# Will this change to a Trainium2 kernel pass its check?

The kernel runs 3 model parts in a row (tinystar, lstm, stablelm) on the 8 cores of one Trainium2 chip. It is written with Tile and Bass and kept as a source tree under src/, which a build step joins into one file. The check builds it, runs it in the instruction-level simulator with the race detector on, and compares the outputs with a reference. The source before the change passes.

## The change

~~~diff
--- a/src/duet.py
+++ b/src/duet.py
@@ -32,7 +32,7 @@
             s.done(s.pe, self.c.ident)
         return piece
     def by_step(self, n):
-        return lambda s: s.give(("inputs", n // 2), s.dve, cell.by_step(s, s.dve, self.ls, n // 2, n % 2))
+        return lambda s: s.give(("inputs", n // 2, n % 2), s.dve, cell.by_step(s, s.dve, self.ls, n // 2, n % 2))
     def own_inputs(self, i):
         def piece(s):
             s.sp.wait(s.dve, s.dve.n)
@@ -65,14 +65,13 @@
     def spread(self, g):
         return lambda s: self.decode.spread(s, g)
     def pieces(self):
-        low, high = (0, 1), (2, 3)
+        one = lambda n: self.drive(n // 2, range(4), (n % 2,))
         return (
-            (self.second_drive, self.by_step(2), self.by_step(3), self.own_inputs(0), self.turn(2), self.late(3), self.drive(1, low), self.turn(2)),
-            (self.drive(1, high), self.by_step(4), self.by_step(5), self.own_inputs(1), self.columns, self.late(3), self.drive(2, low)),
-            (self.product(0), self.drive(2, (2,)), self.first_rows, self.by_step(6), self.by_step(7), self.turn(2), self.late(3),
-             self.drive(2, (3,)), self.turned_rows(0), self.turn(3), self.warm(4)),
-            (self.drive(3, (0, 1, 2)), self.turn(1), self.statistics, self.late(3), self.own_inputs(2)),
-            (self.drive(3, (3,)), self.turn(3), self.late(3), self.own_inputs(3), self.own_columns, self.qkv(0), self.turn(1), self.warm(2)),
+            (self.second_drive, self.by_step(2), self.by_step(3), self.own_inputs(0), self.turn(2), self.late(3), one(2), self.turn(2)),
+            (one(3), self.by_step(4), self.columns, self.turn(1), self.late(3), self.own_inputs(1), one(4)),
+            (self.product(0), self.by_step(5), self.first_rows, self.turn(2), self.late(3), one(5), self.turned_rows(0), self.turn(2), self.warm(4)),
+            (self.statistics, self.by_step(6), self.late(3), self.own_inputs(2), one(6)),
+            (self.by_step(7), self.turn(3), self.late(3), self.own_inputs(3), self.own_columns, self.qkv(0), one(7), self.turn(2)),
             (self.turn(4), self.late(4), self.qkv(1), self.turn(1), self.rotate, self.turn(1), self.warm(4)),
             (self.product(1), self.queries, self.decode.prepare, self.late(4), self.turn(4), self.scores(0), self.turned_rows(1), self.rows(0)),
             (self.late(4), self.product(2), self.exp, self.turn(4), self.scores(1), self.weigh(0), self.scores(2), self.rows(1), self.weigh(1),
@@ -83,7 +82,7 @@
         inputs = lambda n: lambda: start.send_inputs(ls, self.exchange, n)
         rows = lambda i: lambda: self.outputs.rows(self.exchange, ls, i)
         tokens = lambda: self.outputs.tokens(self.exchange, ls)
-        return ((inputs(4), inputs(5)), (inputs(6), inputs(7)), (lambda: gather(sl.x[:], ls.first[:]),), (), (rows(0),), (), (rows(1),),
+        return ((inputs(4),), (inputs(5), inputs(6)), (lambda: gather(sl.x[:], ls.first[:]), inputs(7)), (), (rows(0),), (), (rows(1),),
                 (rows(2), tokens))
     def run(self, outputs):
         self.outputs = outputs
@@ -98,16 +97,15 @@
             self.stream.pump(s, 2)
             self.keys.turn(s, 4)
         for n, (pieces, sends) in enumerate(zip(self.pieces(), self.sends())):
-            steps.run(lanes, arena, c, ls, n, self.exchange, pieces, sends)
+            steps.run(lanes, arena, c, ls, n, self.exchange, pieces, sends, n < 2)
             if n == 3:
                 norm.power(lanes, c, sl, self.exchange.cc.last_trigger)
                 with Section(lanes, "centre") as s:
                     heads.turned(s, arena, c, sl)
         self.mix()
+        outputs.rows(self.exchange, ls, 3)
         for half in range(2):
             self.exchange.gather(sl.mixall[half][:].rearrange("p r u b -> p r (u b)"), sl.mixt[half][:].rearrange("p u b -> p (u b)"))
-            if half == 0:
-                outputs.rows(self.exchange, ls, 3)
         outputs.store_tokens()
         for i in range(4):
             outputs.store_rows(i)
--- a/src/lstm/cell.py
+++ b/src/lstm/cell.py
@@ -16,12 +16,12 @@
     return n
 def drive(s, arena, c, p, i, quarters, steps=(0, 1)):
     nc = s.lanes.nc
-    s.claim(s.pe, ("inputs", i), ("gates", i % 2))
+    s.claim(s.pe, *(("inputs", i, t) for t in steps), ("gates", i % 2))
     for q in quarters:
         for t in steps:
             out = gate(arena, i, t, q)
             for k in range(FT):
-                nc.tensor.matmul(out, lhsT=p.w_in[:, k, q * P:(q + 1) * P], rhs=p.xs[i][:, t, k, :], start=i > 0 and q == IN and k == 0, stop=False,
+                nc.tensor.matmul(out, lhsT=p.w_in[:, k, q * P:(q + 1) * P], rhs=p.xs[i][:, t, k, :], start=i > 0 and t == 0 and q in (IN, OUT) and k == 0, stop=False,
                                  skip_group_check=True)
             last = nc.tensor.matmul(out, lhsT=p.b_in[:, q * P:(q + 1) * P], rhs=c.ones[:, 0:SEQS], start=False, stop=False, skip_group_check=True)
     s.pe.mark(last)
--- a/src/lstm/steps.py
+++ b/src/lstm/steps.py
@@ -1,6 +1,6 @@
 from src.common.order import Section
 from src.lstm import cell
-def run(lanes, arena, c, p, n, exchange, pieces, after):
+def run(lanes, arena, c, p, n, exchange, pieces, after, hold):
     i, t = divmod(n, 2)
     with Section(lanes, f"step{n}") as s:
         s.early(s.pe, arena.pairs[i % 2])
@@ -22,7 +22,7 @@
         s.sp.wait(s.pe, first)
         for piece in pieces:
             piece(s)
-    exchange.gather(p.state[i][:, t], p.send[t][:])
+    exchange.gather(p.state[i][:, t], p.send[t][:], hold=hold)
     for piece in after:
         piece()
 
~~~

## Review

The diff rewrites the piece schedule in src/duet.py, splits the inputs key by step, changes which matmul carries start, and passes hold to gather. How do by_step, second_drive, own_inputs, late and turn in src/duet.py claim and give their tiles?

~~~text
$ cat -n src/duet.py | sed -n '1,80p'
1	from src.common import norm
2	from src.common.order import Section
3	from src.common.types import Act
4	from src.common.warm import warm
5	from src.lstm import cell, project, start, steps
6	from src.lstm.config import EARLY
7	from src.stablelm import attend, heads, load, output
8	class Duet:
9	    def __init__(self, lanes, arena, c, ls, sl, keys, stream, exchange, ins, vectors):
10	        self.lanes, self.arena, self.c, self.ls, self.sl, self.stream, self.exchange = lanes, arena, c, ls, sl, stream, exchange
11	        self.keys, self.decode = keys, attend.Decode(lanes.nc, arena, c, sl)
12	        self.own, self.vectors, self.ins = lanes.dma(), vectors, ins
13	    def turn(self, n):
14	        return lambda s: self.keys.turn(s, n)
15	    def pump(self, n):
16	        return lambda s: self.stream.pump(s, n)
17	    def late(self, n):
18	        def piece(s):
19	            s.sp.wait(s.dve, s.dve.n)
20	            self.stream.pump(s, n)
21	        return piece
22	    def drive(self, i, quarters, step=(0, 1)):
23	        return lambda s: cell.drive(s, self.arena, self.c, self.ls, i, quarters, step)
24	    def second_drive(self, s):
25	        s.pe.wait(s.dve, s.dve.n)
26	        self.drive(0, range(4), (1,))(s)
27	    def columns(self, s):
28	        load.columns(s, self.arena, self.c, self.sl, 4)
29	    def warm(self, n):
30	        def piece(s):
31	            warm(s, self.arena, 5, self.c.ident[:], self.ls.w_back[:, 0, :], n)
32	            s.done(s.pe, self.c.ident)
33	        return piece
34	    def by_step(self, n):
35	        return lambda s: s.give(("inputs", n // 2), s.dve, cell.by_step(s, s.dve, self.ls, n // 2, n % 2))
36	    def own_inputs(self, i):
37	        def piece(s):
38	            s.sp.wait(s.dve, s.dve.n)
39	            project.own_columns(s, self.c, self.ls, i, self.own)
40	        return piece
41	    def product(self, i):
42	        return lambda s: project.product(s, self.arena, self.c, self.ls, i, 7)
43	    def turned_rows(self, i):
44	        return lambda s: project.turned(s, self.arena, self.c, self.ls, i, 7)
45	    def first_rows(self, s):
46	        project.first_rows(s, self.arena, self.c, self.ls, 6)
47	    def statistics(self, s):
48	        heads.statistics(s, self.sl)
49	    def own_columns(self, s):
50	        load.own_input(s, self.c, self.sl, self.own)
51	    def qkv(self, part):
52	        return lambda s: heads.project(s, self.arena, self.c, self.sl, part)
53	    def rotate(self, s):
54	        heads.rotate(s, self.sl)
55	    def queries(self, s):
56	        heads.spread(s, self.arena, self.c, self.sl, self.decode)
57	    def scores(self, g):
58	        return lambda s: self.decode.scores(s, g)
59	    def rows(self, *groups):
60	        return lambda s: self.decode.rows(s, *groups)
61	    def exp(self, s):
62	        self.c.table(s, Act.Exp)
63	    def weigh(self, g):
64	        return lambda s: self.decode.weigh(s, g)
65	    def spread(self, g):
66	        return lambda s: self.decode.spread(s, g)
67	    def pieces(self):
68	        low, high = (0, 1), (2, 3)
69	        return (
70	            (self.second_drive, self.by_step(2), self.by_step(3), self.own_inputs(0), self.turn(2), self.late(3), self.drive(1, low), self.turn(2)),
71	            (self.drive(1, high), self.by_step(4), self.by_step(5), self.own_inputs(1), self.columns, self.late(3), self.drive(2, low)),
72	            (self.product(0), self.drive(2, (2,)), self.first_rows, self.by_step(6), self.by_step(7), self.turn(2), self.late(3),
73	             self.drive(2, (3,)), self.turned_rows(0), self.turn(3), self.warm(4)),
74	            (self.drive(3, (0, 1, 2)), self.turn(1), self.statistics, self.late(3), self.own_inputs(2)),
75	            (self.drive(3, (3,)), self.turn(3), self.late(3), self.own_inputs(3), self.own_columns, self.qkv(0), self.turn(1), self.warm(2)),
76	            (self.turn(4), self.late(4), self.qkv(1), self.turn(1), self.rotate, self.turn(1), self.warm(4)),
77	            (self.product(1), self.queries, self.decode.prepare, self.late(4), self.turn(4), self.scores(0), self.turned_rows(1), self.rows(0)),
78	            (self.late(4), self.product(2), self.exp, self.turn(4), self.scores(1), self.weigh(0), self.scores(2), self.rows(1), self.weigh(1),
79	             self.turned_rows(2), self.scores(3), self.rows(2, 3), self.spread(0), self.spread(1)),
80	        )
~~~

The lines show piece lists of steps 0 to 7 and that by_step gives an inputs key of one index, which the diff splits by step; the start before step 0 lies past line 80. From the diff's second file: how does gate place a step and quarter, and what do drive and by_step claim, start and write?

~~~text
$ cat -n src/lstm/cell.py | sed -n '1,80p'
1	from src.common import moves
2	from src.common.types import P, Act, Alu
3	from src.lstm.config import CELL, FORGET, FT, IN, KT, OUT, SEQS
4	def gate(arena, i, t, q, n=1):
5	    bank = t if q < OUT else 1 - t
6	    return arena.bank(2 * (i % 2) + bank)[:, q * SEQS:(q + n) * SEQS]
7	def fold(s, p):
8	    both = p.w_in[:, 0:2, :]
9	    s.dve.mark(s.lanes.nc.vector.tensor_tensor(both, both, p.w_in[:, FT:KT, :], Alu.add))
10	    s.hand(s.dve, p.w_in)
11	def by_step(s, lane, p, i, t):
12	    src = p.xt[2 * i + t]
13	    view = src[:].rearrange("p r (f b) -> p f b r", f=FT)
14	    n = moves.copy(s, lane, p.xs[i][:, t].rearrange("p f (b r) -> p f b r", r=8), view)
15	    s.done(lane, p.xs[i], src)
16	    return n
17	def drive(s, arena, c, p, i, quarters, steps=(0, 1)):
18	    nc = s.lanes.nc
19	    s.claim(s.pe, ("inputs", i), ("gates", i % 2))
20	    for q in quarters:
21	        for t in steps:
22	            out = gate(arena, i, t, q)
23	            for k in range(FT):
24	                nc.tensor.matmul(out, lhsT=p.w_in[:, k, q * P:(q + 1) * P], rhs=p.xs[i][:, t, k, :], start=i > 0 and q == IN and k == 0, stop=False,
25	                                 skip_group_check=True)
26	            last = nc.tensor.matmul(out, lhsT=p.b_in[:, q * P:(q + 1) * P], rhs=c.ones[:, 0:SEQS], start=False, stop=False, skip_group_check=True)
27	    s.pe.mark(last)
28	    s.done(s.pe, p.w_in, p.b_in, p.xs[i], c.ones, arena.pairs[i % 2])
29	def back(s, arena, p, i, t, state):
30	    nc, counts = s.lanes.nc, []
31	    for q in range(4):
32	        for k in range(KT):
33	            last = nc.tensor.matmul(gate(arena, i, t, q), lhsT=p.w_back[:, k, q * P:(q + 1) * P], rhs=state[:, k, :],
34	                                    start=i + t == 0 and q in (IN, OUT) and k == 0, stop=k == KT - 1, skip_group_check=True)
35	            if (q, k) in ((IN, 0), (CELL, KT - 1), (OUT, KT - 1)):
36	                counts.append(s.pe.mark(last))
37	    s.done(s.pe, p.w_back, arena.pairs[i % 2])
38	    s.give(p.w_back.name, s.pe)
39	    return counts
40	def advance(s, arena, p, i, t, most, ready):
41	    nc = s.lanes.nc
42	    old, new = p.cell[t], p.cell[1 - t]
43	    flat = p.gate[:].rearrange("p q b -> p (q b)")
44	    s.act.wait(s.pe, most)
45	    sig = s.act.mark(nc.scalar.activation(flat[:, 0:CELL * SEQS], gate(arena, i, t, IN, 2), Act.Sigmoid))
46	    tan = s.act.mark(nc.scalar.activation(p.gate[:, CELL, :], gate(arena, i, t, CELL), Act.Tanh))
47	    s.dve.wait(s.act, sig)
48	    s.dve.mark(nc.vector.tensor_tensor(p.prod[:, 1, :], p.gate[:, FORGET, :], old[:], Alu.mult))
49	    s.dve.wait(s.act, tan)
50	    s.dve.mark(nc.vector.tensor_tensor(p.prod[:, 0, :], p.gate[:, IN, :], p.gate[:, CELL, :], Alu.mult))
51	    s.dve.wait_self()
52	    n = s.dve.mark(nc.vector.tensor_tensor(new[:], p.prod[:, 0, :], p.prod[:, 1, :], Alu.add))
53	    s.act.wait(s.pe, ready)
54	    out = s.act.mark(nc.scalar.activation(p.gate[:, OUT, :], gate(arena, i, t, OUT), Act.Sigmoid))
55	    s.give(("gates", i % 2), s.act, out)
56	    s.done(s.act, arena.pairs[i % 2])
57	    s.act.wait(s.dve, n)
58	    n = s.act.mark(nc.scalar.activation(p.prod[:, 0, :], new[:], Act.Tanh))
59	    s.dve.wait(s.act, n)
60	    s.hand(s.act, p.gate, p.prod, new)
61	    s.dve.mark(nc.vector.tensor_tensor(p.send[t][:], p.gate[:, OUT, :], p.prod[:, 0, :], Alu.mult))
62	    s.hand(s.dve, p.send[t])
63	    s.hand(s.dve, p.gate, p.prod, *p.cell, skip=1)
~~~

From the hunk of src/lstm/steps.py: in which order do the step's matmuls, gate reads, the gives of the gates key and the pieces stand, and where is the gather issued relative to them?

~~~text
$ cat -n src/lstm/steps.py | sed -n '1,40p'
1	from src.common.order import Section
2	from src.lstm import cell
3	def run(lanes, arena, c, p, n, exchange, pieces, after):
4	    i, t = divmod(n, 2)
5	    with Section(lanes, f"step{n}") as s:
6	        s.early(s.pe, arena.pairs[i % 2])
7	        if n == 0:
8	            state = p.h0t
9	            cell.back(s, arena, p, 0, 0, state)
10	            ready, _ = (cell.by_step(s, s.dve, p, 0, k) for k in range(2))
11	            s.pe.wait(s.dve, ready)
12	            cell.drive(s, arena, c, p, 0, (0, 1, 2), (0,))
13	            first = most = s.pe.n
14	            cell.drive(s, arena, c, p, 0, (3,), (0,))
15	            ready = s.pe.n
16	            s.done(s.pe, state)
17	        else:
18	            state = p.state[(n - 1) // 2]
19	            first, most, ready = cell.back(s, arena, p, i, t, state[:, (n - 1) % 2])
20	            s.hand(s.pe, state)
21	        cell.advance(s, arena, p, i, t, most, ready)
22	        s.sp.wait(s.pe, first)
23	        for piece in pieces:
24	            piece(s)
25	    exchange.gather(p.state[i][:, t], p.send[t][:])
26	    for piece in after:
27	        piece()
~~~

cell.py lines 4 to 28 and 55 show that banks are t or 1 - t of a pair, that ACT gives the gates key at OUT, and steps.py shows advance before pieces. From claim, give, done and hand there: how does src/common/order.py resolve a key, a missing key and a repeated give?

~~~text
$ cat -n src/common/order.py | sed -n '1,80p'
1	class Lane:
2	    def __init__(self, engine, sem):
3	        self.engine, self.sem, self.n, self.seen = engine, sem, 0, {}
4	    def mark(self, inst, by=1):
5	        inst.then_inc(self.sem, by)
6	        self.n += by
7	        return self.n
8	    def wait(self, other, n):
9	        if n > self.seen.get(other, 0):
10	            self.engine.wait_ge(other.sem, n)
11	            self.seen[other] = n
12	    def wait_self(self):
13	        self.wait(self, self.n)
14	class Lanes:
15	    def __init__(self, tc, dmas):
16	        nc = tc.nc
17	        self.tc, self.nc = tc, nc
18	        self.spare = [tc.alloc_semaphore(f"dma{i}") for i in range(dmas)]
19	        self.pe = Lane(nc.tensor, tc.alloc_semaphore("lane_pe"))
20	        self.act = Lane(nc.scalar, tc.alloc_semaphore("lane_act"))
21	        self.dve = Lane(nc.vector, tc.alloc_semaphore("lane_dve"))
22	        self.pool = Lane(nc.gpsimd, tc.alloc_semaphore("lane_pool"))
23	        self.sp = Lane(nc.sync, None)
24	        self.dmas = []
25	    def dma(self):
26	        lane = Lane(None, self.spare.pop(0))
27	        self.dmas.append(lane)
28	        return lane
29	class Section:
30	    def __init__(self, lanes, name):
31	        self.lanes, self.name, self.keys, self.credits, self.arrivals = lanes, name, {}, {}, {}
32	        self.ends, self.hands, self.banks = {}, [], {}
33	        self.pe, self.act, self.dve, self.pool, self.sp = lanes.pe, lanes.act, lanes.dve, lanes.pool, lanes.sp
34	    def _all(self):
35	        return [self.pe, self.act, self.dve, self.pool, self.sp, *self.lanes.dmas]
36	    def __enter__(self):
37	        for lane in self._all():
38	            lane.n, lane.seen = 0, {}
39	        self.guard = self.lanes.tc.tile_critical(name=self.name, done=self.keys)
40	        self.guard.__enter__()
41	        return self
42	    def done(self, lane, *tensors):
43	        self.banks.update({(lane, t.name): (lane.n, t) for t in tensors if t.name.startswith("banks")})
44	        self.ends.setdefault(lane, {}).update((t.name, t) for t in tensors if not t.name.startswith("banks"))
45	    def hand(self, lane, *tensors, skip=0):
46	        self.hands.append((lane, lane.n + skip, tensors))
47	    def early(self, lane, *tensors):
48	        lane.engine.clobber_nop([lane.engine.lower_ap(t[:]) for t in tensors])
49	    def give(self, what, lane, n=None):
50	        self.credits.setdefault(what, []).append((lane, lane.n if n is None else n))
51	    def claim(self, lane, *what):
52	        for one in what:
53	            for other, n in self.credits.pop(one, ()):
54	                lane.wait(other, n)
55	    def arrived(self, lane, tensor):
56	        for dma, n in self.arrivals.get(tensor.name, ()):
57	            lane.wait(dma, n)
58	    def load(self, lane, out, in_, *tensors, engine=None, run=None):
59	        cap = {"max_dma_last_dim": run} if run else {}
60	        n = lane.mark((engine or self.lanes.nc.sync).dma_start(out=out, in_=in_, **cap), 16)
61	        if tensors:
62	            self.done(lane, *tensors)
63	        return n
64	    def __exit__(self, *args):
65	        if args[0] is None:
66	            for (lane, _), (n, bank) in self.banks.items():
67	                self.keys.setdefault((lane.sem, n), []).append(bank[:])
68	            for lane, n, tensors in self.hands:
69	                self.keys.setdefault((lane.sem, min(n, lane.n)), []).extend(t[:] for t in tensors)
70	            for lane in self._all():
71	                if lane.n:
72	                    self.keys.setdefault((lane.sem, lane.n), []).extend(t[:] for t in self.ends.get(lane, {}).values())
73	        return self.guard.__exit__(*args)
~~~

Beside order.py, the diff passes hold to exchange.gather and reorders the gathers. Where in src are gather, hold, the inputs key, xt, xs and send_inputs defined, placed and used?

~~~text
$ grep -rnE 'def gather|hold|"inputs"|\bxt\b|\bxs\b|send_inputs|def trigger|last_trigger' src
src/duet.py:35:        return lambda s: s.give(("inputs", n // 2), s.dve, cell.by_step(s, s.dve, self.ls, n // 2, n % 2))
src/duet.py:83:        inputs = lambda n: lambda: start.send_inputs(ls, self.exchange, n)
src/duet.py:92:            start.send_inputs(ls, self.exchange, n, hold=n == 1)
src/duet.py:103:                norm.power(lanes, c, sl, self.exchange.cc.last_trigger)
src/schedule.py:43:    buffers = [*(t[:] for t in (*ts.kvall, *ls.xt, *ls.state, sl.x, *sl.mixall, *sl.y2all)), *outputs.buffers()]
src/common/exchange.py:16:    def gather(self, every, mine, pattern="R p f -> S p R f", hold=False):
src/common/exchange.py:20:        self.cc.wait_inc(sem, inc, acquire=[every], block_collective=hold)
src/lstm/start.py:17:def send_inputs(p, exchange, n, hold=False):
src/lstm/start.py:18:    exchange.gather(p.xt[n][:], p.xsend[:, n].rearrange("p f b -> p (f b)"), hold=hold)
src/lstm/project.py:6:    src = p.xs[i][:, :, bass.ds(c.pid % FT, 1), :].rearrange("p t f b -> p t (f b)")
src/lstm/project.py:7:    s.load(lane, p.xown[:, 2 * i:2 * i + 2, :], src, p.xown, p.xs[i])
src/lstm/cell.py:12:    src = p.xt[2 * i + t]
src/lstm/cell.py:14:    n = moves.copy(s, lane, p.xs[i][:, t].rearrange("p f (b r) -> p f b r", r=8), view)
src/lstm/cell.py:15:    s.done(lane, p.xs[i], src)
src/lstm/cell.py:19:    s.claim(s.pe, ("inputs", i), ("gates", i % 2))
src/lstm/cell.py:24:                nc.tensor.matmul(out, lhsT=p.w_in[:, k, q * P:(q + 1) * P], rhs=p.xs[i][:, t, k, :], start=i > 0 and q == IN and k == 0, stop=False,
src/lstm/cell.py:28:    s.done(s.pe, p.w_in, p.b_in, p.xs[i], c.ones, arena.pairs[i % 2])
src/lstm/plan.py:6:        self.xt = [early.take(f"ls_xt{n}", [P, 8, FT * PER], BF16) for n in range(STEPS)]
src/lstm/plan.py:10:        self.xs = [act.take(f"ls_xs{i}", [P, 2, FT, SEQS], BF16) for i in range(4)]
~~~

order.py lines 49 to 54 show that give appends to a list per key and claim pops all of it; a missing key adds no wait. The grep put xt at src/lstm/plan.py:6 and xs at line 10, and by_step now reads xt[5] to xt[7] later. Which regions do early and act take from?

~~~text
$ cat -n src/lstm/plan.py | sed -n '1,45p'
1	from src.common.types import BF16, F32, P
2	from src.lstm.config import FT, HID, KT, PER, SEQS, STEPS
3	class Plan:
4	    def __init__(self, arena):
5	        early = arena.region("act", skip=3072)
6	        self.xt = [early.take(f"ls_xt{n}", [P, 8, FT * PER], BF16) for n in range(STEPS)]
7	        act = arena.region("act", skip=12 * 1024)
8	        self.state = [act.take(f"ls_state{i}", [P, 2, KT, SEQS], BF16) for i in range(4)]
9	        self.h0t = act.take("ls_h0t", [P, KT, SEQS], BF16)
10	        self.xs = [act.take(f"ls_xs{i}", [P, 2, FT, SEQS], BF16) for i in range(4)]
11	        self.xown = act.take("ls_xown", [P, STEPS, SEQS], BF16)
12	        self.send = [act.take(f"ls_send{i}", [P, SEQS], BF16) for i in range(2)]
13	        self.cell = [act.take(f"ls_cell{i}", [P, SEQS], F32) for i in range(2)]
14	        self.gate = act.take("ls_gate", [P, 4, SEQS], F32)
15	        self.prod = act.take("ls_prod", [P, 2, SEQS], F32)
16	        self.xsend = act.take("ls_xsend", [P, STEPS, FT, PER], BF16)
17	        self.yt = act.take("ls_yt", [P, 2, SEQS], BF16)
18	        self.y1 = [act.take(f"ls_y1{i}", [SEQS, 2, P], BF16) for i in range(4)]
19	        self.y0 = arena.region("act", skip=46080).take("y0", [P, FT * P], BF16)
20	        const = arena.region("const", skip=11 * 1024)
21	        self.w_own = const.take("ls_w_own", [P, KT, P], BF16)
22	        self.b_in = const.take("ls_b_in", [1, 4 * P], BF16)
23	        self.b_own = const.take("ls_b_own", [P, 1], F32)
24	        raw = arena.region("raw")
25	        self.w_in = raw.take("ls_w_in", [P, KT, 4 * P], BF16)
26	        self.w_back = raw.take("ls_w_back", [P, KT, 4 * P], BF16)
27	        self.h0 = [arena.region("ring", skip=(8 + 9 * i) * 1024).take(f"ls_h0{i}", [SEQS, HID // 2], BF16) for i in range(2)]
28	        late = arena.region("ring", skip=62 * 1024)
29	        self.c0 = late.take("ls_c0", [SEQS, P], BF16)
30	        self.b_row = late.take("ls_b_row", [1, P], BF16)
31	        self.first = late.take("ls_first", [P, P], BF16)
~~~

plan.py places xt in early, and the diff keeps xt[5] to xt[7] in use until steps 2, 3 and 4. Which tiles are taken from the same bytes as early or act, and which file builds them?

~~~text
$ grep -rnE 'early|\bact\b ?=|Region|def take|\.take\(|def turn|def pump|\.bank\(|pairs' src
src/duet.py:13:    def turn(self, n):
src/duet.py:15:    def pump(self, n):
src/duet.py:43:    def turned_rows(self, i):
src/duet.py:131:            d.take(s, 0)
src/duet.py:132:            d.take(s, 1)
src/duet.py:140:            d.take(s, 2)
src/duet.py:141:            d.take(s, 3)
src/tinystar/start.py:26:    s.done(s.act, p.maskt, arena.pairs[3])
src/tinystar/start.py:27:    s.done(s.pe, arena.pairs[3])
src/tinystar/start.py:30:    gap = arena.region("act", skip=36 * 1024).take("gap", [P, 2 * P], F32)
src/tinystar/start.py:43:        s.done(s.pe, arena.pairs[2], c.ident)
src/tinystar/start.py:44:        s.done(s.dve, arena.pairs[2])
src/tinystar/start.py:58:        s.done(s.pe, arena.pairs[2], c.ident)
src/tinystar/start.py:59:        s.done(s.dve, arena.pairs[2])
src/tinystar/project.py:24:    out = arena.bank(0)[:, 0:P]
src/tinystar/project.py:29:    s.done(s.dve, arena.pairs[0])
src/tinystar/project.py:30:    s.done(s.pe, p.wkv[l], arena.pairs[0])
src/tinystar/project.py:34:        out = arena.bank(2 + n)[:, 0:P]
src/tinystar/project.py:47:            s.done(lane, arena.pairs[1 + n // 2])
src/tinystar/project.py:50:    s.done(s.pe, p.ht, *arena.pairs[1:])
src/tinystar/project.py:61:        counts = queries(s, arena, p, l, p.slots.take(), tiles)
src/tinystar/plan.py:6:        act = arena.region("act")
src/tinystar/plan.py:7:        self.x = [act.take(f"ts_x{h}", [P, part.stop - part.start], F32) for h, part in enumerate(PARTS)]
src/tinystar/plan.py:8:        self.kvall = [act.take("ts_kvall0", [P, 8, P], BF16)]
src/tinystar/plan.py:9:        self.wkv = [act.take("ts_wkv0", [P, KT, P], BF16)]
src/tinystar/plan.py:10:        act = arena.region("act", skip=12 * 1024)
src/tinystar/plan.py:11:        self.kvall.append(act.take("ts_kvall1", [P, 8, P], BF16))
src/tinystar/plan.py:12:        self.wkv.append(act.take("ts_wkv1", [P, KT, P], BF16))
src/tinystar/plan.py:13:        self.xn = act.take("ts_xn", [P, D], BF16)
src/tinystar/plan.py:14:        self.ht = act.take("ts_ht", [P, KT, P], BF16)
src/tinystar/plan.py:15:        self.qt = act.take("ts_qt", [P, GROUPS, 512], BF16)
src/tinystar/plan.py:16:        self.kt = act.take("ts_kt", [P, JT, P], BF16)
src/tinystar/plan.py:17:        self.kv = act.take("ts_kv", [P, P], BF16)
src/tinystar/plan.py:18:        self.vrow = act.take("ts_vrow", [P, JT, P], BF16)
src/tinystar/plan.py:19:        self.vt = act.take("ts_vt", [P, JT, E + 2], BF16)
src/tinystar/plan.py:20:        self.st = act.take("ts_st", [P, 2, 6], F32)
src/tinystar/plan.py:21:        self.mv = act.take("ts_mv", [P, 2], F32)
src/tinystar/plan.py:22:        self.rstd = act.take("ts_rstd", [P, 1], F32)
src/tinystar/plan.py:23:        self.top = act.take("ts_top", [P, 12], BF16)
src/tinystar/plan.py:24:        self.pt = [act.take(f"ts_pt{i}", [P, 512], BF16) for i in range(4)]
(210 lines in all)
~~~

plan.py lines 5 to 12 put xt in act from 3072 and state and xs from 12 KB; tinystar/plan.py takes act at 0 and 12 KB. Open so far: who else lies below 12 KB while xt[5] to xt[7] wait, and which banks the reordered turn, columns and product use. Which regions and sizes, and bank uses, are printed in src?

~~~text
$ grep -rnE 'arena\.region\(|^(FT|KT|PER|SEQS|STEPS|EARLY|IN|FORGET|CELL|OUT|IN, .*|HID|FT, .*) ?=|def (turn|pump|columns|bank|region|fill|statistics)\b|act\.take\("?sl|arena, [4-7]|^    def (take|load)' src
src/duet.py:13:    def turn(self, n):
src/duet.py:15:    def pump(self, n):
src/duet.py:27:    def columns(self, s):
src/duet.py:31:            warm(s, self.arena, 5, self.c.ident[:], self.ls.w_back[:, 0, :], n)
src/duet.py:47:    def statistics(self, s):
src/tinystar/config.py:3:KT = D // 128
src/tinystar/start.py:30:    gap = arena.region("act", skip=36 * 1024).take("gap", [P, 2 * P], F32)
src/tinystar/plan.py:6:        act = arena.region("act")
src/tinystar/plan.py:10:        act = arena.region("act", skip=12 * 1024)
src/tinystar/plan.py:29:        self.tokens = arena.region("act", skip=37 * 1024).take("ts_tokens", [P, D], BF16)
src/tinystar/plan.py:30:        const = arena.region("const", skip=2048)
src/tinystar/plan.py:32:        late = arena.region("act", skip=43904)
src/tinystar/plan.py:40:        ring = arena.region("ring")
src/tinystar/attend.py:66:    def turn(self, g, unit):
src/tinystar/attend.py:138:        warm(s, arena, 4, c.ident[:], p.qt[:, 0, :], 2)
src/common/norm.py:20:def turn(s, c, bank, ps, tiles, ready):
src/common/moves.py:2:def turn(s, c, out, tiles, rows=slice(0, P)):
src/common/arena.py:15:    def take(self, name, shape, dtype):
src/common/arena.py:31:    def region(self, name, skip=0):
src/common/arena.py:34:    def bank(self, i, n=1):
src/common/stream.py:15:    def load(self, view):
src/common/stream.py:23:    def take(self):
src/common/stream.py:33:    def pump(self, s, n=1):
src/common/order.py:58:    def load(self, lane, out, in_, *tensors, engine=None, run=None):
src/common/consts.py:7:        region = arena.region("const")
src/common/consts.py:31:    def load_core(self, s):
src/lstm/config.py:2:KT = HID // 128
src/lstm/config.py:3:FT = 6
src/lstm/config.py:5:IN, FORGET, CELL, OUT = range(4)
src/lstm/config.py:6:EARLY = 4
src/lstm/plan.py:5:        early = arena.region("act", skip=3072)
src/lstm/plan.py:7:        act = arena.region("act", skip=12 * 1024)
src/lstm/plan.py:19:        self.y0 = arena.region("act", skip=46080).take("y0", [P, FT * P], BF16)
src/lstm/plan.py:20:        const = arena.region("const", skip=11 * 1024)
src/lstm/plan.py:24:        raw = arena.region("raw")
src/lstm/plan.py:27:        self.h0 = [arena.region("ring", skip=(8 + 9 * i) * 1024).take(f"ls_h0{i}", [SEQS, HID // 2], BF16) for i in range(2)]
src/lstm/plan.py:28:        late = arena.region("ring", skip=62 * 1024)
src/stablelm/config.py:3:KT = D // 128
src/stablelm/plan.py:7:        const = arena.region("const", skip=14 * KB + 512)
src/stablelm/plan.py:16:        self.w = [arena.region("ring", skip=skip * KB).take(f"sl_w{n}", [P, KT, OWN], BF16) for n, skip in (("q", 0), ("k", 9), ("v", 54))]
(57 lines in all)
~~~

The grep gave no full answer on bank numbers; its printed lines show the stablelm plan with const and ring regions and stop at line 16 of that file, so tiles of stablelm may lie under xt. From src/stablelm/plan.py: which tiles of the sl plan lie in act, at which offsets, and could they meet xt[5] to xt[7] in steps 2 to 4?

~~~text
$ cat -n src/stablelm/plan.py | sed -n '1,75p'
1	from src.common.types import BF16, F32, P
2	from src.stablelm.config import BATCH, CHUNK, GROUPS, HALF, HEADS, KT, OWN, PER, ROT, RUN
3	KB = 1024
4	VALUES = (("ring", 18 * KB), ("ring", 27 * KB), ("ring", 36 * KB), ("ring", 45 * KB), ("raw", 0), ("ring", 0), ("keys", 0), ("keys", 8 * KB))
5	class Plan:
6	    def __init__(self, arena):
7	        const = arena.region("const", skip=14 * KB + 512)
8	        self.rows = const.take("sl_rows", [2 * KT, P], BF16)
9	        self.vec = const.take("sl_vec", [P, 2 * KT], F32)
10	        self.bias = const.take("sl_bias", [1, 3 * OWN], BF16)
11	        self.cs16 = const.take("sl_cs16", [P, 4, ROT], BF16)
12	        self.cs = const.take("sl_cs", [P, 4, ROT], F32)
13	        self.stack = const.take("sl_stack", [P, OWN // HEADS], BF16)
14	        self.place = const.take("sl_place", [P, PER], F32)
15	        self.quarter = const.take("sl_quarter", [P, GROUPS], F32)
16	        self.w = [arena.region("ring", skip=skip * KB).take(f"sl_w{n}", [P, KT, OWN], BF16) for n, skip in (("q", 0), ("k", 9), ("v", 54))]
17	        self.w_o = arena.region("ring", skip=9 * KB).take("sl_w_o", [P, KT, OWN], BF16)
18	        keys = arena.region("keys")
19	        self.keys = [keys.take(f"sl_k{i}", [P, CHUNK, P, 2], BF16) for i in range(BATCH // CHUNK)]
20	        keys = arena.region("keys", skip=P)
21	        self.raw = [keys.take(f"sl_raw{i}", [P, CHUNK, RUN], BF16) for i in range(BATCH // CHUNK)]
22	        places = [(name, skip + at) for name, skip in VALUES for at in (0, 4 * KB)]
23	        self.values = [arena.region(name, skip=skip).take(f"sl_v{i}", [P, CHUNK, RUN], BF16) for i, (name, skip) in enumerate(places)]
24	        early = arena.region("act")
25	        self.x = early.take("sl_x", [P, 8, P], BF16)
26	        self.xown = early.take("sl_xown", [P, OWN], BF16)
27	        self.st = early.take("sl_st", [P, 2, 6], F32)
28	        self.mv = early.take("sl_mv", [P, 2], F32)
29	        self.rstd = early.take("sl_rstd", [P, 1], F32)
30	        self.stat = early.take("sl_stat", [P, 8, GROUPS], F32)
31	        early = arena.region("act", skip=3 * KB)
32	        self.qkv = early.take("sl_qkv", [P, 3 * OWN], F32)
33	        self.rot = early.take("sl_rot", [P, 2, 8 * 2 * ROT], F32)
34	        self.qd = early.take("sl_qd", [P, OWN], BF16)
35	        self.qx = early.take("sl_qx", [P, 2, HEADS, BATCH], BF16)
36	        late = arena.region("act", skip=8 * KB)
37	        self.y2all = [late.take(f"sl_y2all{i}", [P, 8, OWN], BF16) for i in range(2)]
38	        self.xn = arena.region("act", skip=43904).take("sl_xn", [P, HALF], BF16)
39	        dead = arena.region("const", skip=2 * KB)
40	        self.scores = dead.take("sl_scores", [P, GROUPS, P], F32)
41	        self.back = dead.take("sl_back", [P, GROUPS, P], BF16)
42	        self.weights = dead.take("sl_weights", [P, GROUPS, P], BF16)
43	        self.px = [dead.take(f"sl_px{g}", [P, 2, 8, PER], BF16) for g in range(GROUPS)]
44	        self.conv = dead.take("sl_conv", [P, 2, P], F32)
45	        assert dead.at <= arena.region("const", skip=11 * KB).at
46	        self.ht = arena.region("act", skip=26112).take("sl_ht", [P, KT, P], BF16)
47	        late = arena.region("act", skip=16 * KB)
48	        self.m1 = late.take("sl_m1", [P, HEADS, P], BF16)
49	        self.mix32 = late.take("sl_mix32", [P, OWN], F32)
50	        self.mixb = late.take("sl_mixb", [P, OWN], BF16)
51	        self.mixt = [late.take(f"sl_mixt{i}", [P, 2, P // 2], BF16) for i in range(2)]
52	        self.y2 = [late.take(f"sl_y2{i}", [P, OWN], BF16) for i in range(2)]
53	        late = arena.region("act", skip=30 * KB)
54	        self.mixall = [late.take(f"sl_mixall{i}", [P, 8, 2, P // 2], BF16) for i in range(2)]
~~~

The diff passes hold to gather at src/lstm/steps.py line 25, and the first grep put gather at line 16 of src/common/exchange.py with hold as block_collective. What does gather wait on, which semaphore and count does it use, and what is hold there?

~~~text
$ cat -n src/common/exchange.py | sed -n '1,45p'
1	from concourse import mybir
2	from concourse.replica_groups import get_cc_xor_peer_info
3	from src.common.types import CORES, GROUPS
4	NODE = 128
5	class Exchange:
6	    def __init__(self, tc, sems, buffers):
7	        self.tc, self.used = tc, 0
8	        self.open = tc.collective(replica_groups=GROUPS, shared_outs=buffers, sems=sems)
9	    def __enter__(self):
10	        self.cc = self.open.__enter__()
11	        return self
12	    def __exit__(self, *args):
13	        if args[0] is None:
14	            assert self.used == len(self.cc.sems), f"{self.used} sends"
15	        return self.open.__exit__(*args)
16	    def gather(self, every, mine, pattern="R p f -> S p R f", hold=False):
17	        sem = self.cc.sems[self.used]
18	        self.used += 1
19	        inc = self.cc.remote_dma_broadcast_einops(every, mine, remote_sem=sem, repeat=pattern)
20	        self.cc.wait_inc(sem, inc, acquire=[every], block_collective=hold)
21	    def to_first(self, every, mine, slot):
22	        sem = self.cc.sems[self.used]
23	        self.used += 1
24	        peers = [get_cc_xor_peer_info(r, r) for r in range(CORES)]
25	        for arm in self.tc.SwitchCoreId([mybir.EngineType.Pool], n=NODE):
26	            r = arm.logical % CORES
27	            peer = get_cc_xor_peer_info(arm.logical, r)
28	            self.cc.remote_dma(slot(r), mine, remote_sem=sem, pid=peer.peer_pid, routing_id=peer.peer_routing_id, dma_engine_mask=peer.peer_dma_mask)
29	            if r == 0:
30	                self.cc.wait_inc(sem, sum(p.peer_dma_mask.bit_count() for p in peers), acquire=[every])
~~~

stablelm/plan.py lines 31 to 33 put sl_qkv at act 3 KB, where lstm/plan.py:5 puts xt; exchange.py lines 17 to 20 show one semaphore per gather and hold as block_collective. The new step 4 holds by_step(7) and qkv(0), so who writes sl_qkv in src/stablelm/heads.py, in what bank, and what does statistics call and hand over?

~~~text
$ cat -n src/stablelm/heads.py | sed -n '1,75p'
1	from src.common import moves, norm
2	from src.common.types import P, Alu, Axis
3	from src.stablelm.config import BATCH, E, EPS, GROUPS, HEADS, KT, OWN, PER, ROT
4	def halves(p):
5	    x = p.x[:].rearrange("b r n -> b (r n)")
6	    return [x[:, h * 512:(h + 1) * 512] for h in range(2)]
7	def statistics(s, p):
8	    norm.stats(s, halves(p), p, EPS)
9	    s.hand(s.dve, p.x)
10	def turned(s, arena, c, p):
11	    ready = [norm.centre(s, p.xn[:, h * 512:(h + 1) * 512], x, p) for h, x in enumerate(halves(p))]
12	    s.done(s.dve, p.mv, p.rstd, p.xn, p.x)
13	    for h, lane in enumerate((s.dve, s.act)):
14	        n = norm.turn(s, c, 6 + h, arena.bank16(6 + h), [p.xn[:, k * P:(k + 1) * P] for k in range(4 * h, 4 * h + 4)], ready[h])
15	        lane.wait(s.pe, n)
16	        scaled(s, lane, arena, p, h)
17	    s.done(s.pe, p.xn, c.ident, arena.pairs[3])
18	def scaled(s, lane, arena, p, h):
19	    ps = arena.bank16(6 + h)
20	    for k in (*range(4 * h, 4 * h + 4), *range(8 + 4 * h, 12 + 4 * h)):
21	        i = k % 4
22	        norm.scale(s, lane, p.ht[:, k, :], ps[:, i * P:(i + 1) * P], p.vec[:, k:k + 1], p.vec[:, KT + k:KT + k + 1])
23	    s.give(6 + h, lane)
24	    s.give(("ht", h), lane)
25	    s.done(lane, p.ht, p.vec, arena.pairs[3])
26	def project(s, arena, c, p, n):
27	    nc = s.lanes.nc
28	    bank, cols = 6 + n % 2, slice(n * OWN, (n + 1) * OWN)
29	    s.claim(s.pe, bank)
30	    ps = arena.bank(bank)[:, 0:OWN]
31	    for h in range(2):
32	        s.claim(s.pe, ("ht", h))
33	        for k in (*range(4 * h, 4 * h + 4), *range(8 + 4 * h, 12 + 4 * h)):
34	            nc.tensor.matmul(ps, lhsT=p.ht[:, k, :], rhs=p.w[n][:, k, :], start=k == 0, stop=False)
35	    k = s.pe.mark(nc.tensor.matmul(ps, lhsT=c.ones[:, 0:P], rhs=p.bias[:, cols], start=False, stop=True))
36	    s.give(p.w[n].name, s.pe, k)
37	    lane = s.dve if n % 2 else s.act
38	    s.give(bank, lane, moves.copy_after(s, lane, p.qkv[:, cols], ps, (s.pe, k)))
39	    s.give("qkv", lane)
40	    s.hand(s.pe, p.ht)
41	    s.done(s.pe, p.w[n], p.bias, c.ones, arena.pairs[3])
42	    s.done(lane, p.qkv, arena.pairs[3])
43	def rotate(s, p):
44	    nc = s.lanes.nc
45	    x = p.qkv[:, 0:2 * OWN].rearrange("p (h t r) -> p h t r", h=2 * HEADS, r=ROT)[:, :, 0:2, :]
46	    a, b = (p.rot[:, i, :].rearrange("p (h t r) -> p h t r", t=2, r=ROT) for i in range(2))
47	    s.dve.wait_self()
48	    s.dve.mark(nc.vector.tensor_tensor(a, x, p.cs[:, 0:2, :].unsqueeze(1).to_broadcast([P, 2 * HEADS, 2, ROT]), Alu.mult))
49	    for t in range(2):
50	        one = p.cs[:, 2 + t:3 + t, :].to_broadcast([P, 2 * HEADS, ROT])
51	        s.dve.mark(nc.vector.tensor_tensor(b[:, :, t, :], x[:, :, 1 - t, :], one, Alu.mult))
52	    s.dve.wait_self()
53	    n = s.dve.mark(nc.vector.tensor_tensor(x, a, b, Alu.add))
54	    s.dve.wait_self()
55	    q, k = p.qkv[:, 0:OWN], p.qkv[:, OWN:2 * OWN]
56	    s.dve.mark(nc.vector.tensor_tensor(k, q, k, Alu.mult))
57	    s.dve.wait_self()
58	    s.dve.mark(nc.vector.tensor_reduce(p.stat[:, 7, :], k.rearrange("p (h e) -> p h e", e=E), axis=Axis.X, op=Alu.add))
59	    moves.copy_after(s, s.act, p.qd[:], q, (s.dve, n))
60	    s.done(s.dve, p.qkv, p.rot, p.cs, p.stat)
61	    s.done(s.act, p.qkv, p.qd)
62	def regroup(s, p, ps, values, out, picks, rows=slice(0, P)):
63	    nc, n = s.lanes.nc, rows.stop - rows.start
64	    spread = p.conv[:, picks, 0:n].rearrange("p (c j) -> p c j", j=PER)
65	    cols = n // PER
66	    first = rows.start // PER
67	    wide = values[:, first:first + cols].unsqueeze(2).to_broadcast([P, cols, PER])
68	    k = s.dve.mark(nc.vector.tensor_tensor(spread, wide, p.place[:].unsqueeze(1).to_broadcast([P, cols, PER]), Alu.mult))
69	    s.pe.wait(s.dve, k)
70	    k = s.pe.mark(nc.tensor.matmul(ps[rows, 0:GROUPS], lhsT=p.conv[:, picks, 0:n], rhs=p.quarter[:], start=True, stop=True))
71	    k = moves.copy_after(s, s.dve, out[rows], ps[rows, 0:GROUPS], (s.pe, k))
72	    s.done(s.pe, p.conv, p.quarter)
73	    s.done(s.dve, p.conv, p.place, p.stat)
74	    return k
75	def spread(s, arena, c, p, decode):
~~~

heads.py lines 28 to 39 answer that bank 6 serves qkv(0), ACT writes only its OWN columns of sl_qkv; statistics (lines 7 to 9) calls norm.stats, whose body was not read, and hands over p.x. Still open: the new turn(1) after columns on bank 4 in step 1. Which claims, gives and banks do load.columns and the keys' turn use?

~~~text
$ grep -rnE '^class |def (columns|turn|__init__|pump)|arena\.bank|bank16|claim\(s\.pe|self\.bank|s\.give\((4|5|bank|ban|out)|arrived|^(D|SEQS|PER|OWN) =' src/stablelm
src/stablelm/config.py:4:OWN = HEADS * E
src/stablelm/output.py:8:        ps = arena.bank(2 + half)[rows, 0:OWN]
src/stablelm/plan.py:5:class Plan:
src/stablelm/plan.py:6:    def __init__(self, arena):
src/stablelm/attend.py:6:class Decode:
src/stablelm/attend.py:7:    def __init__(self, nc, arena, c, p):
src/stablelm/attend.py:22:        s.claim(s.pe, bank)
src/stablelm/attend.py:23:        ps = self.arena.bank(bank)[:, 0:P].rearrange("p (h b) -> p h b", b=PER)
src/stablelm/attend.py:25:            s.claim(s.pe, ("turned", keys.name))
src/stablelm/attend.py:37:    def turned_scores(self, g):
src/stablelm/attend.py:38:        return self.arena.bank(SCORES[g])[:, P:2 * P]
src/stablelm/attend.py:43:            counts.append(moves.copy(s, s.act, p.scores[:, g, :], self.arena.bank(SCORES[g])[:, 0:P]))
src/stablelm/attend.py:89:        s.claim(s.pe, bank)
src/stablelm/attend.py:91:        ps = self.arena.bank(bank)[:, 0:8 * PER]
src/stablelm/attend.py:94:            s.arrived(s.pe, values)
src/stablelm/attend.py:103:        src = self.arena.bank(MIX[g])[:, 0:8 * PER].rearrange("p (b h s) -> p s h b", h=HEADS, s=2)
src/stablelm/attend.py:116:        s.claim(s.pe, 6)
src/stablelm/attend.py:117:        s.give(6, s.dve, regroup(s, self.p, self.arena.bank(6), self.p.stat[:, 5, :], self.p.stat[:, 6, :], half, rows))
src/stablelm/attend.py:123:        s.claim(s.pe, half)
src/stablelm/attend.py:124:        ps = self.arena.bank(half)[rows, 0:OWN]
src/stablelm/attend.py:136:        s.claim(s.pe, 7)
src/stablelm/attend.py:138:        out = self.arena.bank16(7)[:, 0:P]
src/stablelm/load.py:14:def columns(s, arena, c, p, bank):
src/stablelm/load.py:16:    ps = arena.bank16(bank)[:, 0:n]
src/stablelm/heads.py:10:def turned(s, arena, c, p):
src/stablelm/heads.py:14:        n = norm.turn(s, c, 6 + h, arena.bank16(6 + h), [p.xn[:, k * P:(k + 1) * P] for k in range(4 * h, 4 * h + 4)], ready[h])
src/stablelm/heads.py:19:    ps = arena.bank16(6 + h)
src/stablelm/heads.py:29:    s.claim(s.pe, bank)
src/stablelm/heads.py:30:    ps = arena.bank(bank)[:, 0:OWN]
src/stablelm/heads.py:32:        s.claim(s.pe, ("ht", h))
src/stablelm/heads.py:38:    s.give(bank, lane, moves.copy_after(s, lane, p.qkv[:, cols], ps, (s.pe, k)))
src/stablelm/heads.py:77:    ps = arena.bank16(6)[:, 0:2 * P]
src/stablelm/heads.py:78:    s.claim(s.pe, 6)
src/stablelm/heads.py:86:    s.claim(s.pe, 7)
src/stablelm/heads.py:87:    s.give(7, s.dve, regroup(s, p, arena.bank(7), p.stat[:, 7, :], p.stat[:, 0, :], 0))
src/stablelm/keys.py:4:class Keys:
src/stablelm/keys.py:5:    def __init__(self, p):
src/stablelm/keys.py:7:    def turn(self, s, n):
src/stablelm/keys.py:11:            s.arrived(s.dve, raw)
~~~

The grep shows no bank or claim on PE in src/stablelm/keys.py; line 11 has DVE wait for an arrival. The body of turn, the rest of load.columns on bank 4, the stream's pump and block_collective were not read and stay open. Does an order, byte or zeroing fault follow from the new schedule?

## Verdict

1. The change makes each drive cover one step, spreads by_step(4) to by_step(7) over steps 1 to 4, keys inputs by step, starts banks in drive only at t=0, and holds the state gathers of steps 0 and 1.
2. Zeroing weighs most. cell.py:4-6 puts t=0 IN to CELL in the pair's first bank and t=0 OUT in its second. For i > 0 the start at IN of t=0, which stood before, and the new one at OUT of t=0 cover both banks before any t=1 matmul, which follows on PE. For i > 0 the old code started each bank at IN of its own step.
3. one(4) in step 1 and one(6) in step 3 claim the gates key, which ACT gives after reading OUT (cell.py:54-55); its IN and CELL reads stand earlier on ACT. advance precedes the pieces (steps.py:21-24).
4. Inputs: for i > 0 each drive either claims its own step's key in the same section or reads xs written in an earlier section and listed by done (cell.py:15). The three drive calls of i = 0 (steps.py:12 and 14, duet.py:26) find no inputs key; there PE waits for DVE's count (steps.py:11, duet.py:25). own_inputs waits for DVE's count, after both steps' copies.
5. xt[7] is now read in step 4, where ACT writes sl_qkv from the same 3 KB start. heads.py:28-39 writes the first OWN columns alone; xt[7] lies seven tiles higher, likely beyond them; PER and OWN, which size the two, were not read as numbers.
6. Open: hold's effect, pump and the turn order. Each gather has its own semaphore (exchange.py:17-20), so a mixed count is unlikely, and a block is likely harmless on symmetric cores.

Forecast: passes.

## The check

~~~text
tile_stack_tinystar_lstm_stablelm.py: 35 modules, 1616 lines
Relative error of output 0 in the simulator: 4.513e-03
Relative error of output 1 in the simulator: 4.837e-03
Relative error of output 2 in the simulator: 5.944e-03
1 passed
~~~

## What the pass rests on

The change passed, so neither the new starts nor the gates claims failed. Its safety rests likely most on the OUT start at t=0, which cell.py lines 4 to 6 place in the pair's second bank. How do the docs describe start and the zeroing of a PSUM bank, and accumulation into one never started?

~~~text
$ grep -rnE 'skip_group_check|start=False|pending.?zero|start flag|start=True.*(bank|zero|clear)|accumulat.*(unwritten|uninit|stale)' docs
(library or docs, not printed)
~~~

docs/trainium-docs/memories/02-psum.md lines 13, 14 and 161 say that start clears the written bits, not the data, of the whole bank in the quadrants the matmul writes, and that a matmul with start=False adds onto the old data at elements whose bit is set and replaces the data at elements whose bit is clear. With the OUT start removed for pair indices 2 and 3 only, do the outputs go wrong?

The start at t == 0 and q == OUT clears the written bits of the bank that also holds the IN, FORGET and CELL gates of t=1 (cell.py:4-6). The changed drive no longer starts that bank at t=1. For i = 1 the start stays, as older tensors may have used the bank. For i = 2 and 3 the patch drops it: the first matmuls there then find the bits set by i = 0 and 1, and add the new gates onto the old sums. No wait changes, so the only fault should be in the numbers.

~~~diff
--- a/src/lstm/cell.py
+++ b/src/lstm/cell.py
@@ -21,7 +21,7 @@
         for t in steps:
             out = gate(arena, i, t, q)
             for k in range(FT):
-                nc.tensor.matmul(out, lhsT=p.w_in[:, k, q * P:(q + 1) * P], rhs=p.xs[i][:, t, k, :], start=i > 0 and t == 0 and q in (IN, OUT) and k == 0, stop=False,
+                nc.tensor.matmul(out, lhsT=p.w_in[:, k, q * P:(q + 1) * P], rhs=p.xs[i][:, t, k, :], start=i > 0 and t == 0 and (q == IN or q == OUT and i == 1) and k == 0, stop=False,
                                  skip_group_check=True)
             last = nc.tensor.matmul(out, lhsT=p.b_in[:, q * P:(q + 1) * P], rhs=c.ones[:, 0:SEQS], start=False, stop=False, skip_group_check=True)
     s.pe.mark(last)
~~~

Wrong values: the build and the run should finish without a race or deadlock, and the comparison should fail on the LSTM's output, because OUT of steps 4 and 6 and three gates of steps 5 and 7 carry old sums.

~~~text
tile_stack_tinystar_lstm_stablelm.py: 35 modules, 1616 lines
Relative error of output 0 in the simulator: 4.513e-03
Relative error of output 1 in the simulator: 1.302e-01
Relative error of output 2 in the simulator: 5.944e-03
E   AssertionError: relative error 1.301741e-01 > 2e-2 in output 1
E   assert 0.13017413219434457 < 0.02
1 failed
~~~

## Why

In src/lstm/cell.py, gate puts IN, FORGET and CELL of t=0 in one bank of a pair and OUT of t=0 in the other, which also holds those three gates of t=1. For i > 0 the changed pieces in src/duet.py drive all of t=0 before t=1, so the starts at IN and OUT of t=0 reach both banks first. Dropping the OUT start for i = 2 and 3 raised the error of output 1 from 4.837e-03 to 1.302e-01. The runs do not isolate the gates claims, the split inputs keys, the hold argument or the reordered sends. In the source before the change and in the version that passed, the first drive matmul into each bank of a pair for i = 2 and 3 carried a start; with the second bank's start removed, the comparison failed.

Read before the verdict: src/duet.py:1-80, src/lstm/cell.py:1-80, src/lstm/steps.py:1-40, src/common/order.py:1-80, src/lstm/plan.py:1-45, src/stablelm/plan.py:1-75, src/common/exchange.py:1-45, src/stablelm/heads.py:1-75.
